# Will this change to a Trainium2 kernel pass its check?

The kernel runs 3 model parts in a row (unet, rnnt, qwen05) on the 8 cores of one Trainium2 chip. It is written with Tile and Bass and kept as a source tree under src/, which a build step joins into one file. The check builds it, runs it in the instruction-level simulator with the race detector on, and compares the outputs with a reference. The source before the change passes.

## The change

~~~diff
--- a/src/common/stream.py
+++ b/src/common/stream.py
@@ -28,14 +28,14 @@
         inst.then_inc(self.gate, 1)
         self.opened += 1
         return self.opened
-    def send(self, groups, gates=()):
+    def send(self, groups, gates=(), depth=RING):
         gates, parts = [*gates] + [self.opened + self.early] * (len(groups) - len(gates)), []
         for gate, group in zip(gates, groups):
             if sum(size(load) for load in group) <= PIECE:
                 parts.append((gate, group))
             else:
                 parts += [(gate, [piece]) for load in group for piece in pieces(load)]
-        done, counts, passed = {}, {}, 0
+        done, counts, passed, sent = {}, {}, 0, []
         with self.tc.tile_critical(done=done):
             for gate, group in parts:
                 if gate > passed:
@@ -43,11 +43,12 @@
                     passed = gate
                 sem = self.ring[self.turn % RING]
                 self.turn += 1
-                if counts.get(sem):
-                    self.queue.wait_ge(sem, counts[sem])
+                if len(sent) >= depth:
+                    self.queue.wait_ge(*sent[-depth])
                 for load in group:
                     self.queue.dma_start(out=load.out, in_=load.source).then_inc(sem, 16)
                 counts[sem] = counts.get(sem, 0) + 16 * len(group)
+                sent.append((sem, counts[sem]))
                 done[(sem, counts[sem])] = [t[:] for t in {load.tensor.name: load.tensor for load in group}.values()]
     def beside(self, loads):
         tensors = {load.tensor.name: load.tensor for load in loads}.values()
--- a/src/qwen05/fold.py
+++ b/src/qwen05/fold.py
@@ -3,7 +3,7 @@
 class Fold(order.Stage):
     def __init__(self, k, p, h, last=False, tiles=(0, 1)):
         self.k, self.p, self.h, self.last, self.tiles = k, p, h, last, tiles
-        self.rows = h.h if 0 in tiles else h.h2
+        self.rows = h.last[tiles[0]]
     def uses(self):
         h = self.h
         return dict(pe=[self.p.fold, *(h.parts[i] for i in self.tiles), h.bank]) | (dict(dve=[h.bank], act=[h.bank]) if self.last else {})
@@ -17,10 +17,14 @@
         if self.last:
             for b, (line, copy) in enumerate(((s.dve, k.nc.vector.tensor_copy), (s.act, k.nc.scalar.copy))):
                 line.wait(s.pe, s.pe.n)
-                s.finished(line, line.up(copy(self.rows[:, cols[b]], h.x[b])), self.rows)
+                s.finished(line, line.up(copy(self.rows[b][h.rows[b], :], h.x[b])), self.rows[b])
     def send(self):
         h = self.h
         if self.last:
             for i in self.tiles:
-                self.k.x.gather([(h.lane + (cf.ROW, cf.MIX)[i], h.slots[i][:], self.rows[16 * i : 16 * i + 16, :])], "R s c -> S (R s) c")
+                moves = []
+                for b, cols in enumerate((slice(0, cf.WIDE), slice(cf.WIDE, cf.C))):
+                    at = h.rows[b].start + 16 * i
+                    moves.append((h.lane + (cf.ROW, cf.MIX)[i], h.slots[i][:, cols], self.rows[b][at : at + 16, :]))
+                self.k.x.gather(moves, "R s c -> S (R s) c")
 
--- a/src/qwen05/norm.py
+++ b/src/qwen05/norm.py
@@ -52,7 +52,7 @@
             act=[x, work.sq, work.scaled, n], pe=[x, work.scaled, k.c.ident, *psum, *k.arena.over(cf.X)], dve=[x, work.sq, work.scaled, n, p.cols, *psum],
             pool=[n, k.c.neg_half])
     def emit(self, s, copies):
-        k, p, x, work, n = self.k, self.p, self.x, self.work, self.work.w
+        k, p, x, work, n = self.k, self.p, self.x, self.work, self.work.w[0:64, :]
         nc, v, ps, twice, at = k.nc, k.nc.vector, k.arena.banks(self.BANK), slice(0, cf.C - cf.FIRST), self.BY_DVE
         s.dve.wait(s.dve, copies[0])
         s.dve.up(v.scalar_tensor_tensor(out=work.sq[:, twice], in0=x[:, twice], scalar=2.0 / cf.C, in1=x[:, twice], op0=ALU.mult, op1=ALU.mult, accum_out=n[:, 1:2]))
--- a/src/qwen05/plan.py
+++ b/src/qwen05/plan.py
@@ -15,8 +15,7 @@
         [self.bank], at = k.arena.over(cf.X), 2 * cf.ROWS * g
         self.span, self.rows = slice(at, at + 2 * cf.ROWS), [slice(at + cf.ROWS * b, at + cf.ROWS * (b + 1)) for b in range(2)]
         self.both, self.x = k.arena.banks(cf.X)[self.span, 0 : cf.WIDE], [k.arena.banks(cf.X)[x, 0 : cf.WIDE] for x in self.rows]
-        self.h2 = put(name("h2"), [cf.ROWS, cf.C], BF16)
-        self.h, self.cols = put(name("h"), [cf.ROWS, cf.C], BF16), put(name("cols"), [128, cf.KT, cf.ROWS], BF16)
+        self.cols, self.h = put(name("cols"), [128, cf.KT, cf.ROWS], BF16), put(name("h"), [cf.ROWS, cf.C], BF16)
         self.sq, self.norm = put(name("sq"), [128, cf.WIDE], BF16), put(name("norm"), [128, 4], F32)
         self.ht = first(name("ht"), [128, 8, cf.KT, cf.ROWS], BF16)
         self.raw = [put(name(f"raw{i}"), [128, cf.HALF], BF16) for i in range(2)]
@@ -29,6 +28,7 @@
         self.mixes, self.mixt = shared(name("mixes"), [cf.ROWS, 8, 128], BF16), put(name("mixt"), [128, 7, cf.ROWS], BF16)
         self.hid = put(name("hid"), [128, 5, cf.HALF], BF16)
         self.part = [put(name(f"part{t}"), [128, cf.C], BF16) for t in range(2)]
+        self.last = [[put(name(f"last{i}{b}"), [128, cf.WIDE], BF16) for b in range(2)] for i in range(2)]
         self.parts = [shared(name(f"parts{t}"), [128, cf.C], BF16) for t in range(2)]
         self.slots = [slots(name(f"slots{t}"), [128, cf.C], BF16) for t in range(2)]
         self.shared = [self.ht, self.mixes, *self.parts, *self.slots]
--- a/src/rnnt/down.py
+++ b/src/rnnt/down.py
@@ -1,13 +1,13 @@
 from src.rnnt import config as cf
 from src.rnnt import project
 def uses(k, p):
-    pair = k.arena.pairs[0]
-    return dict(pe=[p.w_down, p.hid, pair], dve=[pair, p.yrows], act=[pair, p.yrows])
+    psum = k.arena.over(project.BANK)
+    return dict(pe=[p.w_down, p.hid, *psum], dve=[*psum, p.yrows], act=[*psum, p.yrows])
 def emit(k, s, p, hid):
     done = project.products(k, s, p.w_down, [p.hid[:, t, :] for t in range(cf.UP)], [range(cf.UP)], hid)
     copies = []
     for b, (line, copy) in enumerate(((s.dve, k.nc.vector.tensor_copy), (s.act, k.nc.scalar.copy))):
-        line.wait(s.pe, done[b])
+        line.wait(s.pe, done)
         copies.append(line.up(copy(p.yrows[:, project.COLS[b]], project.rows(k)[b])))
     return copies
 
--- a/src/rnnt/plan.py
+++ b/src/rnnt/plan.py
@@ -19,7 +19,7 @@
         group = lambda name, n=1, width=16, dtype=F32: [put(f"r_{name}{g}", [128, n * len(tiles), width], dtype) for g, tiles in enumerate(GROUPS)]
         self.sig, self.cand, self.out, self.fc, self.ig = group("sig", 3), group("cand"), group("out"), group("fc"), group("ig")
         self.trail = group("trail", 1, ROWS, BF16)
-        self.stats, self.mv, self.w = put("r_stats", [64, 2, 6], F32), put("r_mv", [64, 2], F32), put("r_w", [64, 8], F32)
+        self.stats, self.mv, self.w = put("r_stats", [128, 2, 6], F32), put("r_mv", [128, 2], F32), put("r_w", [128, 8], F32)
         self.hn, self.h = put("r_hn", [64, 640], BF16), put("r_h", [128, 5, 64], BF16)
         self.sq, self.scaled = put("r_sq", [64, 640], BF16), put("r_scaled", [64, 640], BF16)
         self.hid = put("r_hid", [128, 10, 64], BF16)
--- a/src/rnnt/project.py
+++ b/src/rnnt/project.py
@@ -4,8 +4,10 @@
 from src.rnnt import config as cf
 ALU, ACTF = mybir.AluOpType, mybir.ActivationFunctionType
 COLS = [slice(b * cf.HALF, (b + 1) * cf.HALF) for b in range(2)]
+BANK = 0
+PARTS = [slice(b * cf.ROWS, (b + 1) * cf.ROWS) for b in range(2)]
 def rows(k):
-    return [k.arena.pairs[0][0 : cf.ROWS, b, 0 : cf.HALF] for b in range(2)]
+    return [k.arena.banks(BANK)[part, 0 : cf.HALF] for part in PARTS]
 def add(k, out, lhs, rhs, start=False):
     return k.nc.tensor.matmul(out, lhsT=lhs, rhs=rhs, start=start, stop=True, skip_group_check=True)
 def bias(k, p, i):
@@ -13,34 +15,33 @@
         mm = add(k, out, k.c.ident[0 : cf.ROWS, 0 : cf.ROWS], p.bias[:, i, COLS[b]])
     return mm
 def seed(k, p, x):
-    with order.section(k, pe=[x, p.bias, k.c.ident, k.arena.pairs[0]]) as s:
+    with order.section(k, pe=[x, p.bias, k.c.ident, *k.arena.over(BANK)]) as s:
         for b, out in enumerate(rows(k)):
             add(k, out, k.c.ident[0 : cf.ROWS, 0 : cf.ROWS], x[0 : cf.ROWS, COLS[b]], start=True)
         s.pe.up(bias(k, p, 0))
 def products(k, s, w, x, groups, ready=None):
     for n, tiles in enumerate(groups):
-        done = []
-        for b, out in enumerate(rows(k)):
-            for t in tiles:
-                if ready and b == 0:
-                    s.pe.wait(*ready[t])
+        for t in tiles:
+            if ready:
+                s.pe.wait(*ready[t])
+            for b, out in enumerate(rows(k)):
                 mm = add(k, out, x[t], w[:, t, COLS[b]])
-            done.append(s.pe.up(mm))
-    return done
+    return s.pe.up(mm)
 def uses(k, p):
-    pair = k.arena.pairs[0]
-    return dict(pe=[p.w_o, *p.trail, pair], act=[pair, p.w, p.hn], dve=[pair, p.stats, p.mv, p.w, p.hn], pool=[p.w, k.c.neg_half])
+    psum = k.arena.over(BANK)
+    return dict(pe=[p.w_o, *p.trail, *psum], act=[*psum, p.w, p.hn], dve=[*psum, p.stats, p.mv, p.w, p.hn], pool=[p.w, k.c.neg_half])
 def emit(k, s, p):
     v, outs = k.nc.vector, rows(k)
-    for b, done in enumerate(products(k, s, p.w_o, p.trails, cf.GROUPS)):
-        s.dve.wait(s.pe, done)
-        s.dve.up(v.bn_stats(out=p.stats[:, b, :], in_=outs[b]))
+    s.dve.wait(s.pe, products(k, s, p.w_o, p.trails, cf.GROUPS))
+    s.dve.wait(s.dve, s.dve.up(v.bn_stats(out=p.stats[:, 0, :], in_=k.arena.banks(BANK)[:, 0 : cf.HALF])))
+    for b in range(2):
+        s.dve.up(v.tensor_copy(p.stats[PARTS[b], 1, :], p.stats[PARTS[1 - b], 0, :]))
     s.dve.own()
     s.dve.wait(s.dve, s.dve.up(v.bn_aggr(out=p.mv[:], in_=p.stats[:])))
     s.pool.wait(s.dve, s.dve.up(v.tensor_scalar(out=p.w[:, 0:1], in0=p.mv[:, 1:2], scalar1=cf.EPS, scalar2=None, op0=ALU.add)))
     s.dve.wait(s.pool, roots.inverse(k, s, p.w[:, 1:2], p.w[:, 0:1]))
     s.act.wait(s.dve, s.dve.up(v.tensor_scalar(
         out=p.w[:, 2:3], in0=p.mv[:, 0:1], scalar1=p.w[:, 1:2], scalar2=-1.0, op0=ALU.mult, op1=ALU.mult)))
-    s.act.up(k.nc.scalar.activation(out=p.hn[:, COLS[1]], in_=outs[1], func=ACTF.Identity, scale=p.w[:, 1:2], bias=p.w[:, 2:3]))
-    s.dve.up(v.tensor_scalar(out=p.hn[:, COLS[0]], in0=outs[0], scalar1=p.mv[:, 0:1], scalar2=p.w[:, 1:2], op0=ALU.subtract, op1=ALU.mult))
+    s.act.up(k.nc.scalar.activation(out=p.hn[:, COLS[1]], in_=outs[1], func=ACTF.Identity, scale=p.w[PARTS[1], 1:2], bias=p.w[PARTS[1], 2:3]))
+    s.dve.up(v.tensor_scalar(out=p.hn[:, COLS[0]], in0=outs[0], scalar1=p.mv[PARTS[0], 0:1], scalar2=p.w[PARTS[0], 1:2], op0=ALU.subtract, op1=ALU.mult))
 
--- a/src/schedule.py
+++ b/src/schedule.py
@@ -30,7 +30,7 @@
         elif stage == "heads":
             send(unet_load.fourth(k, u) + rnnt_load.second(k, r)[:1])
         elif stage == "residual":
-            send(rnnt_load.second(k, r)[1:] + rnnt_load.third(k, r))
+            send(rnnt_load.second(k, r)[1:] + rnnt_load.third(k, r), depth=2)
     def ahead():
         calls = rnnt_layer.ahead(k, r)
         qwen_tables.angles(k, q)
~~~

## Review

The change touches the send ring in src/common/stream.py, PSUM bank use in src/rnnt/project.py and SBUF placement in src/qwen05/plan.py. Which files does src/ hold?

~~~text
$ wc -l src/*
    1 src/NAME
  206 src/build.py
   56 src/common/arena.py
   82 src/common/attend.py
    8 src/common/columns.py
   24 src/common/consts.py
   35 src/common/exchange.py
   12 src/common/fill.py
   35 src/common/groupnorm.py
   29 src/common/kernel.py
    7 src/common/matmul.py
   64 src/common/order.py
    3 src/common/roots.py
   60 src/common/stream.py
    9 src/common/turn.py
    6 src/main.py
   19 src/qwen05/config.py
   31 src/qwen05/down.py
   25 src/qwen05/fold.py
   43 src/qwen05/heads.py
   42 src/qwen05/layer.py
   34 src/qwen05/load.py
   19 src/qwen05/mixed.py
   89 src/qwen05/norm.py
   56 src/qwen05/plan.py
   53 src/qwen05/project.py
   42 src/qwen05/tables.py
   42 src/qwen05/up.py
   14 src/rnnt/config.py
   12 src/rnnt/down.py
   28 src/rnnt/first.py
   24 src/rnnt/layer.py
   23 src/rnnt/load.py
   80 src/rnnt/lstm.py
   30 src/rnnt/plan.py
   45 src/rnnt/project.py
   39 src/rnnt/up.py
   79 src/schedule.py
   18 src/shards.py
   13 src/unet/config.py
   19 src/unet/conv.py
    6 src/unet/enter.py
   22 src/unet/heads.py
   24 src/unet/layer.py
   31 src/unet/leave.py
   33 src/unet/load.py
   59 src/unet/norms.py
   41 src/unet/plan.py
   78 src/unet/project.py
 1850 total
~~~

The listing shows 47 or so source files, with stream.py at 60 lines. How does send in src/common/stream.py pick a semaphore, count it and wait on it before the change, and what do gate, early and RING hold?

~~~text
$ cat -n src/common/stream.py | sed -n '1,60p'
1	from typing import NamedTuple
2	from src.common.arena import BYTES
3	RING = 4
4	PIECE = 340_000
5	class Load(NamedTuple):
6	    tensor: object
7	    out: object
8	    source: object
9	def whole(tensor, source):
10	    return Load(tensor, tensor[:], source)
11	def size(load):
12	    n = BYTES[load.tensor.dtype]
13	    for x in load.out.shape:
14	        n *= x
15	    return n
16	def pieces(load):
17	    n, count = load.out.shape[1], -(-size(load) // PIECE)
18	    step = -(-n // count)
19	    return [Load(load.tensor, load.out[:, x : min(x + step, n)], load.source[:, x : min(x + step, n)]) for x in range(0, n, step)]
20	class Stream:
21	    def __init__(self, k):
22	        self.tc, self.queue = k.tc, k.nc.sync
23	        self.ring = [k.tc.alloc_semaphore(f"load{i}") for i in range(RING)]
24	        self.gate, self.opened, self.turn = k.tc.alloc_semaphore("gate"), 0, 0
25	        self.early = 0
26	        self.other, self.batches = k.nc.scalar, 0
27	    def open(self, inst):
28	        inst.then_inc(self.gate, 1)
29	        self.opened += 1
30	        return self.opened
31	    def send(self, groups, gates=()):
32	        gates, parts = [*gates] + [self.opened + self.early] * (len(groups) - len(gates)), []
33	        for gate, group in zip(gates, groups):
34	            if sum(size(load) for load in group) <= PIECE:
35	                parts.append((gate, group))
36	            else:
37	                parts += [(gate, [piece]) for load in group for piece in pieces(load)]
38	        done, counts, passed = {}, {}, 0
39	        with self.tc.tile_critical(done=done):
40	            for gate, group in parts:
41	                if gate > passed:
42	                    self.queue.wait_ge(self.gate, gate)
43	                    passed = gate
44	                sem = self.ring[self.turn % RING]
45	                self.turn += 1
46	                if counts.get(sem):
47	                    self.queue.wait_ge(sem, counts[sem])
48	                for load in group:
49	                    self.queue.dma_start(out=load.out, in_=load.source).then_inc(sem, 16)
50	                counts[sem] = counts.get(sem, 0) + 16 * len(group)
51	                done[(sem, counts[sem])] = [t[:] for t in {load.tensor.name: load.tensor for load in group}.values()]
52	    def beside(self, loads):
53	        tensors = {load.tensor.name: load.tensor for load in loads}.values()
54	        landed = self.tc.alloc_semaphore(f"load_act{self.batches}")
55	        self.batches += 1
56	        with self.tc.tile_critical(done={(landed, 16 * len(loads)): [t[:] for t in tensors]}):
57	            if self.opened + self.early:
58	                self.other.wait_ge(self.gate, self.opened + self.early)
59	            for load in loads:
60	                self.other.dma_start(out=load.out, in_=load.source).then_inc(landed, 16)
~~~

src/rnnt/project.py is the file whose PSUM placement changes: the change packs both row blocks into bank 0. Which tiles, banks and regions does src/common/arena.py hold?

~~~text
$ cat -n src/common/arena.py | sed -n '1,56p'
1	from concourse import mybir
2	F32, BF16 = mybir.dt.float32, mybir.dt.bfloat16
3	BYTES = {F32: 4, BF16: 2}
4	BANK = 512
5	KB = 1024
6	SIZE = 207 * KB + 512
7	REGIONS = {
8	    "consts": (0, 1.75),
9	    "tables": (1.75, 11.25),
10	    "unet out": (11.25, 12.5),
11	    "unet weights": (12.5, 27.5),
12	    "rnnt rows": (12.5, 15.25),
13	    "qwen first": (15.25, 22.5),
14	    "rnnt weights": (27.5, 109),
15	    "unet gathers": (54, 62),
16	    "unet convs": (62, 68.5),
17	    "qwen weights 1": (27.5, 70.5),
18	    "qwen half 0": (70.75, 97.75),
19	    "qwen shared": (97.75, 109),
20	    "qwen half 1": (109, 141.5),
21	    "unet work": (109, 145.5),
22	    "rnnt work": (109, 141.5),
23	    "rnnt vectors": (145.5, 151.5),
24	    "rnnt state": (165.5, 166.25),
25	    "rnnt out": (22.5, 27.5),
26	    "unet slots": (151.75, 161.75),
27	    "qwen weights 0": (162, 205),
28	    "zeros": (162, 164),
29	    "unet more": (164, 165.5),
30	    "angles": (205, 207.5),
31	    "qwen slots": (162, 190),
32	}
33	class Arena:
34	    def __init__(self, tc):
35	        self.nc = tc.nc
36	        self.slab = self.nc.alloc_sbuf_tensor("arena", [128, SIZE], mybir.dt.uint8)
37	        self.base = self.nc.sbuf_base - SIZE
38	        sizes = {0: 2, 2: 1, 3: 1, 4: 2, 6: 2}
39	        self.psum = {n: self.nc.alloc_psum_tensor(f"banks{n}", [128, count, BANK], F32) for n, count in sizes.items()}
40	        self.pairs = {n // 2: self.psum[n] for n in (0, 4, 6)}
41	    def banks(self, n):
42	        return self.psum[n][:, 0, :] if n in self.psum else self.psum[n - 1][:, 1, :]
43	    def over(self, *banks):
44	        return [t for n, t in self.psum.items() if not banks or {n, n + t.shape[1] - 1} & set(banks)]
45	    def region(self, name):
46	        return Region(self, *(int(kb * KB) for kb in REGIONS[name]))
47	class Region:
48	    def __init__(self, arena, at, end):
49	        self.arena, self.at, self.end = arena, at, end
50	    def __call__(self, name, shape, dtype):
51	        size = BYTES[dtype]
52	        for n in shape[1:]:
53	            size *= n
54	        at, self.at = self.at, self.at + -(-size // 32) * 32
55	        assert at % 32 == 0 and self.at <= self.end, (name, self.at / KB, self.end / KB)
56	        return self.arena.nc.alloc_sbuf_tensor_at(name, list(shape), dtype, offset=self.arena.base + at)
~~~

arena.py lines 7-32 gave the regions and lines 47-56 the bump allocator with an end assertion. Which regions does src/qwen05/plan.py draw from, and in what order are tiles placed there?

~~~text
$ cat -n src/qwen05/plan.py | sed -n '1,56p'
1	from src.common.arena import BF16, F32
2	from src.qwen05 import config as cf
3	class Weights:
4	    def __init__(self, k, i):
5	        put = k.arena.region(f"qwen weights {i}")
6	        self.layer = i
7	        self.q, self.k, self.v = (put(f"q{i}_w{n}", [128, 7, 128], BF16) for n in "qkv")
8	        self.o = put(f"q{i}_wo", [128, 7, cf.C], BF16)
9	        self.gate, self.up = put(f"q{i}_wg", [128, 7, cf.HID], BF16), put(f"q{i}_wu", [128, 7, cf.HID], BF16)
10	        self.down = put(f"q{i}_wd", [128, 5, cf.C], BF16)
11	class Half:
12	    def __init__(self, k, put, first, shared, slots, g):
13	        self.g, self.tiles, self.lane = g, (2 * g, 2 * g + 1), cf.LANES * g
14	        name = lambda n: f"q{'ab'[g]}_{n}"
15	        [self.bank], at = k.arena.over(cf.X), 2 * cf.ROWS * g
16	        self.span, self.rows = slice(at, at + 2 * cf.ROWS), [slice(at + cf.ROWS * b, at + cf.ROWS * (b + 1)) for b in range(2)]
17	        self.both, self.x = k.arena.banks(cf.X)[self.span, 0 : cf.WIDE], [k.arena.banks(cf.X)[x, 0 : cf.WIDE] for x in self.rows]
18	        self.h2 = put(name("h2"), [cf.ROWS, cf.C], BF16)
19	        self.h, self.cols = put(name("h"), [cf.ROWS, cf.C], BF16), put(name("cols"), [128, cf.KT, cf.ROWS], BF16)
20	        self.sq, self.norm = put(name("sq"), [128, cf.WIDE], BF16), put(name("norm"), [128, 4], F32)
21	        self.ht = first(name("ht"), [128, 8, cf.KT, cf.ROWS], BF16)
22	        self.raw = [put(name(f"raw{i}"), [128, cf.HALF], BF16) for i in range(2)]
23	        self.t1 = [put(name(f"t1{i}"), [128, cf.HALF], BF16) for i in range(2)]
24	        self.t2 = [put(name(f"t2{i}"), [128, cf.HALF], BF16) for i in range(2)]
25	        self.q, self.k = put(name("q"), [128, cf.HALF], BF16), put(name("k"), [128, cf.HALF], BF16)
26	        self.vt, self.v = put(name("vt"), [128, cf.HALF], BF16), put(name("v"), [128, 2, 128], BF16)
27	        self.soft = put(name("soft"), [128, 4, 4], F32)
28	        self.mix = [put(name(f"mix{t}"), [128, 128], BF16) for t in range(2)]
29	        self.mixes, self.mixt = shared(name("mixes"), [cf.ROWS, 8, 128], BF16), put(name("mixt"), [128, 7, cf.ROWS], BF16)
30	        self.hid = put(name("hid"), [128, 5, cf.HALF], BF16)
31	        self.part = [put(name(f"part{t}"), [128, cf.C], BF16) for t in range(2)]
32	        self.parts = [shared(name(f"parts{t}"), [128, cf.C], BF16) for t in range(2)]
33	        self.slots = [slots(name(f"slots{t}"), [128, cf.C], BF16) for t in range(2)]
34	        self.shared = [self.ht, self.mixes, *self.parts, *self.slots]
35	class Plan:
36	    def __init__(self, k):
37	        put = k.arena.region("tables")
38	        self.mask, self.perm = put("q_mask", [128, 128], BF16), put("q_perm", [128, 128], BF16)
39	        self.same, self.fold = put("q_same", [128, 16], F32), put("q_fold", [128, 2, cf.ROWS], BF16)
40	        self.cos, self.sin = put("q_cos", [128, cf.T], BF16), put("q_sin", [128, cf.T], BF16)
41	        self.bv = put("q_bv", [128, 2, 128], BF16)
42	        self.rows, self.cols = put("q_rows", [4 + 4 * cf.KT, 128], BF16), put("q_cols", [128, 4 + 4 * cf.KT], F32)
43	        self.gains = self.cols[:, 4:].rearrange("p (n t) -> p n t", t=cf.KT)
44	        put = k.arena.region("angles")
45	        self.angles = [put(f"q_angle{i}", [128, 4, 32], BF16) for i in range(2)]
46	        self.angles4 = [put(f"q_angle4{i}", [128, 4, 4, 32], BF16) for i in range(2)]
47	        places = [k.arena.region(f"qwen half {g}") for g in range(2)]
48	        put = places[1]
49	        self.p = [put(f"q_p{i}", [128, 512], BF16) for i in range(4)]
50	        self.pt = [put(f"q_pt{i}", [128, 512], BF16) for i in range(2)]
51	        self.sg = [put(f"q_sg{i}", [128, cf.HALF], F32) for i in range(2)]
52	        others = [k.arena.region(f"qwen {name}") for name in ("first", "shared", "slots")]
53	        out = k.arena.region("rnnt out")
54	        self.halves = [Half(k, place, *others, g) for g, place in enumerate(places)]
55	        self.out1 = [out(f"q_out1{t}", [128, cf.FIRST], BF16) for t in range(4)]
56	        self.shared = [*self.out1, *(t for h in self.halves for t in h.shared)]
~~~

The listing shows src/qwen05/norm.py at 89 lines, where emit now slices work.w to 64 rows. Which classes are defined there, and where do they use work.w?

~~~text
$ cat -n src/qwen05/norm.py | sed -n '1,80p'
1	from concourse import mybir
2	from src.common import order
3	from src.common import roots
4	from src.common import turn
5	from src.qwen05 import config as cf
6	ALU, ACTF = mybir.AluOpType, mybir.ActivationFunctionType
7	class Norm:
8	    def __init__(self, k, p, h, gain, bank):
9	        self.k, self.p, self.h, self.gain, self.bank = k, p, h, gain, bank
10	    def uses(self):
11	        k, h, psum = self.k, self.h, self.k.arena.over(self.bank)
12	        return dict(pe=[h.h, k.c.ident, *psum], act=[h.bank, h.sq, h.norm, h.h], dve=[h.bank, h.norm, h.h, self.p.cols, *psum], pool=[h.norm, k.c.neg_half])
13	    def step(self, s, step):
14	        v, h, n = self.k.nc.vector, self.h, self.h.norm
15	        if step == 0:
16	            s.act.wait(s.pe, s.pe.n)
17	            s.dve.wait(s.act, s.act.up(self.k.nc.scalar.activation(
18	                out=h.sq[h.span, :], in_=h.both, func=ACTF.Square, scale=cf.C**-0.5, accum_out=n[h.span, 0:1])))
19	            for b in range(2):
20	                s.dve.up(v.tensor_copy(n[h.rows[b], 1:2], n[h.rows[1 - b], 0:1]))
21	            s.dve.own()
22	            s.pool.wait(s.dve, s.dve.up(v.tensor_scalar(
23	                out=n[h.span, 2:3], in0=n[h.span, 0:1], scalar1=n[h.span, 1:2], scalar2=cf.EPS, op0=ALU.add, op1=ALU.add)))
24	            self.rooted = roots.inverse(self.k, s, n[h.span, 3:4], n[h.span, 2:3], h.span.start)
25	        elif step == 1:
26	            s.dve.wait(s.pool, self.rooted)
27	            s.act.wait(s.pool, self.rooted)
28	            scale = [n[rows, 3:4] for rows in h.rows]
29	            self.scaled = [(s.dve, s.dve.up(v.tensor_scalar_mul(h.h[:, 0 : cf.WIDE], h.x[0], scale[0])))]
30	            self.scaled.append((s.act, s.act.up(self.k.nc.scalar.activation(out=h.h[:, cf.WIDE :], in_=h.x[1], func=ACTF.Copy, scale=scale[1]))))
31	        elif step == 2:
32	            for line, count in self.scaled:
33	                s.pe.wait(line, count)
34	            ps = self.k.arena.banks(self.bank)
35	            s.dve.wait(s.pe, s.pe.up(turn.blocks(self.k, ps, [h.h[:, t * 128 : t * 128 + 128] for t in range(cf.KT)], cf.ROWS)))
36	            ps = turn.view(ps, 128, cf.KT * cf.ROWS).rearrange("p (k s) -> p k s", s=cf.ROWS)
37	            gain = self.p.gains[:, self.gain, :].unsqueeze(2).broadcast_to([128, cf.KT, cf.ROWS])
38	            s.finished(s.dve, s.dve.up(v.tensor_tensor(out=h.cols[:], in0=ps, in1=gain, op=ALU.mult)), h.cols)
39	    def send(self):
40	        send(self.k, self.h)
41	def send(k, h, hold=False):
42	    k.x.gather([(h.lane + cf.ROW, h.ht[:].rearrange("p r k s -> p r (k s)"), h.cols[:].rearrange("p k s -> p (k s)"))], "R p f -> S p R f", hold)
43	class First(order.Stage):
44	    BANK = 2
45	    BY_DVE = 384
46	    def __init__(self, k, p, rows, work):
47	        self.k, self.p, self.x, self.work = k, p, rows, work
48	    def uses(self):
49	        k, p, x, work, n = self.k, self.p, self.x, self.work, self.work.w
50	        psum = k.arena.over(self.BANK)
51	        return dict(
52	            act=[x, work.sq, work.scaled, n], pe=[x, work.scaled, k.c.ident, *psum, *k.arena.over(cf.X)], dve=[x, work.sq, work.scaled, n, p.cols, *psum],
53	            pool=[n, k.c.neg_half])
54	    def emit(self, s, copies):
55	        k, p, x, work, n = self.k, self.p, self.x, self.work, self.work.w
56	        nc, v, ps, twice, at = k.nc, k.nc.vector, k.arena.banks(self.BANK), slice(0, cf.C - cf.FIRST), self.BY_DVE
57	        s.dve.wait(s.dve, copies[0])
58	        s.dve.up(v.scalar_tensor_tensor(out=work.sq[:, twice], in0=x[:, twice], scalar=2.0 / cf.C, in1=x[:, twice], op0=ALU.mult, op1=ALU.mult, accum_out=n[:, 1:2]))
59	        s.act.wait(s.dve, copies[0])
60	        s.act.wait(s.act, copies[1])
61	        s.dve.wait(s.act, s.act.up(nc.scalar.activation(out=work.sq[:, twice.stop :], in_=x[:, twice.stop :], func=ACTF.Square, scale=cf.C**-0.5, accum_out=n[:, 0:1])))
62	        s.dve.own()
63	        s.pool.wait(s.dve, s.dve.up(v.tensor_scalar(out=n[:, 2:3], in0=n[:, 0:1], scalar1=n[:, 1:2], scalar2=cf.EPS, op0=ALU.add, op1=ALU.add)))
64	        s.pe.wait(s.dve, copies[0])
65	        s.pe.wait(s.act, copies[1])
66	        for h in p.halves:
67	            mine = k.c.ident[0:64, 32 * h.g : 32 * h.g + 32]
68	            for b, to, part in ((0, 0, slice(0, cf.WIDE)), (1, 0, slice(cf.WIDE, cf.FIRST)), (1, cf.FIRST - cf.WIDE, twice)):
69	                out = h.x[b][:, to : to + part.stop - part.start]
70	                s.pe.up(nc.tensor.matmul(out, lhsT=mine, rhs=x[:, part], start=to == 0, stop=True, skip_group_check=True))
71	        rooted = roots.inverse(k, s, n[:, 3:4], n[:, 2:3])
72	        tiles = [work.scaled[:, t * 128 : t * 128 + 128] for t in range(cf.FIRST // 128)]
73	        s.dve.wait(s.pool, rooted)
74	        s.dve.wait(s.act, copies[1])
75	        s.pe.wait(s.dve, s.dve.up(v.tensor_scalar_mul(work.scaled[:, 0:at], x[:, 0:at], n[:, 3:4])))
76	        turn.blocks(k, ps, tiles[: at // 128], 64)
77	        s.act.wait(s.pool, rooted)
78	        s.pe.wait(s.act, s.act.up(nc.scalar.activation(out=work.scaled[:, at:], in_=x[:, at:], func=ACTF.Copy, scale=n[:, 3:4])))
79	        s.dve.wait(s.pe, s.pe.up(turn.blocks(k, ps, tiles[at // 128 :], 64, at // 2)))
80	        turned = turn.view(ps, 128, cf.FIRST // 2).rearrange("p (k s) -> p k s", s=64)
~~~

qwen05/plan.py sizes depend on constants such as C, WIDE, HALF, KT and ROWS. What values does src/qwen05/config.py give them, so that the region sums can be worked?

~~~text
$ cat -n src/qwen05/config.py | sed -n '1,19p'
1	T = 512
2	C = 896
3	KT = 7
4	HALF = 256
5	ROWS = 32
6	WIDE = 448
7	HEAD = 64
8	HEADS = 7
9	HID = 608
10	HT = ((0, 128), (128, 128), (256, 128), (384, 128), (512, 96))
11	EPS = 1e-6
12	FILL = 6
13	STEP_FILL = (1, 2)
14	WARM = (0, 6, 2, 0)
15	ROW, MIX, PART, LANES = 0, 1, 2, 4
16	OUT = 8
17	FIRST = 640
18	X = 3
19	MASKED = -(2.0**100)
~~~

rnnt/plan.py grows r_stats, r_mv and r_w to 128 partitions in a bump region. What is placed there and with what sizes?

~~~text
$ cat -n src/rnnt/plan.py | sed -n '1,30p'
1	from src.common.arena import BF16, F32
2	from src.rnnt.config import GROUPS, ROWS, VECTORS
3	COUNT = sum(n for _, n in VECTORS)
4	class Plan:
5	    def __init__(self, k):
6	        put = k.arena.region("rnnt weights")
7	        self.w_in, self.w_back = put("r_win", [128, 5, 2560], BF16), put("r_wback", [128, 5, 2560], BF16)
8	        self.w_o = put("r_wo", [128, 5, 640], BF16)
9	        self.w_up, self.w_down = put("r_wup", [128, 5, 1280], BF16), put("r_wdown", [128, 10, 640], BF16)
10	        put = k.arena.region("rnnt vectors")
11	        self.rows, self.cols = put("r_rows", [COUNT, 128], BF16), put("r_cols", [128, COUNT], F32)
12	        self.bias = put("r_bias", [64, 2, 640], BF16)
13	        self.hc = [put("r_h0", [16, 640], BF16), put("r_c0", [16, 640], BF16)]
14	        put = k.arena.region("rnnt rows")
15	        self.yrows = put("r_yrows", [64, 640], BF16)
16	        put = k.arena.region("rnnt work")
17	        state = k.arena.region("rnnt state")
18	        self.state0, self.cell, self.seed = state("r_state0", [128, 80], BF16), state("r_cell", [128, 5, 16], F32), state("r_seed", [128, 20], BF16)
19	        group = lambda name, n=1, width=16, dtype=F32: [put(f"r_{name}{g}", [128, n * len(tiles), width], dtype) for g, tiles in enumerate(GROUPS)]
20	        self.sig, self.cand, self.out, self.fc, self.ig = group("sig", 3), group("cand"), group("out"), group("fc"), group("ig")
21	        self.trail = group("trail", 1, ROWS, BF16)
22	        self.stats, self.mv, self.w = put("r_stats", [64, 2, 6], F32), put("r_mv", [64, 2], F32), put("r_w", [64, 8], F32)
23	        self.hn, self.h = put("r_hn", [64, 640], BF16), put("r_h", [128, 5, 64], BF16)
24	        self.sq, self.scaled = put("r_sq", [64, 640], BF16), put("r_scaled", [64, 640], BF16)
25	        self.hid = put("r_hid", [128, 10, 64], BF16)
26	        self.trails = [t[:, i, :] for t in self.trail for i in range(t.shape[1])]
27	        at, self.col = 0, {}
28	        for name, n in VECTORS:
29	            self.col[name] = self.cols[:, at : at + n]
30	            at += n
~~~

The changed products takes groups from project.emit and down.emit, and ready from down.emit. In which order does src/rnnt/layer.py emit seed, the steps, the projection and the mlp?

~~~text
$ cat -n src/rnnt/layer.py | sed -n '1,24p'
1	from src.common import fill
2	from src.common import order
3	from src.rnnt import config as cf
4	from src.rnnt import down
5	from src.rnnt import first
6	from src.rnnt import lstm
7	from src.rnnt import project
8	from src.rnnt import up
9	def ahead(k, p):
10	    return first.ahead(k, p, cf.AHEAD)
11	def prepare(k, p):
12	    first.prepare(k, p)
13	def steps(k, p, y, yrows, yout):
14	    return lstm.run(k, p, y, yrows, yout)
15	def mlp(k, p, yrows, behind):
16	    project.seed(k, p, yrows)
17	    parts = {}
18	    for uses in (project.uses(k, p), up.uses(k, p), down.uses(k, p), dict(pe=[p.w_in]), behind.uses()):
19	        for line, tensors in uses.items():
20	            parts[line] = parts.get(line, []) + tensors
21	    with order.section(k, dict(pool=[p.w]), **parts) as s:
22	        project.emit(k, s, p)
23	        fill.emit(k, k.arena.banks(6), p.w_in, cf.FILL)
24	        behind.emit(s, down.emit(k, s, p, up.emit(k, s, p)))
~~~

Half regions now hold 1792 bytes more, and cols, h and sq move 3584, 1344 and 1792 bytes lower. Which tiles does First in norm.py write for each half?

~~~text
$ cat -n src/qwen05/norm.py | sed -n '80,89p'
80	        turned = turn.view(ps, 128, cf.FIRST // 2).rearrange("p (k s) -> p k s", s=64)
81	        for h in p.halves:
82	            for lo, hi in ((0, 5), (5, 7)):
83	                gain = p.gains[:, 0, lo:hi].unsqueeze(2).broadcast_to([128, hi - lo, cf.ROWS])
84	                done = s.dve.up(v.tensor_tensor(out=h.cols[:, lo:hi, :], in0=turned[:, 0 : hi - lo, 32 * h.g : 32 * h.g + 32], in1=gain, op=ALU.mult))
85	            s.finished(s.dve, done, h.cols)
86	    def send(self):
87	        for h in self.p.halves:
88	            send(self.k, h, hold=h.g == 1)
89	        self.k.x.gather([(cf.OUT, self.p.out1[t][:], self.x[16 * t : 16 * t + 16, :]) for t in range(4)], "R s c -> S (R s) c")
~~~

Placement in the rnnt work region depends on GROUPS and ROWS. What values does src/rnnt/config.py hold, so that the end of r_hid can be worked against the half 1 tiles?

~~~text
$ cat -n src/rnnt/config.py | sed -n '1,14p'
1	C = 640
2	HALF = 320
3	KT = 5
4	SEQ = 16
5	STEPS = 4
6	ROWS = SEQ * STEPS
7	GROUPS = ((0, 1), (2, 3, 4))
8	BANKS = (3, 4, 5)
9	AHEAD = 76
10	UP = 10
11	EPS = 1e-5
12	FILL = 6
13	BY_DVE = 3
14	VECTORS = (("b_in", 20), ("b_mup", 10), ("g_m", 5), ("b_m", 5))
~~~

The work region ends r_hid at 8768 bytes (2240 groups, 640 trail, 128 stats, mv and w, 1280, 640, 1280, 1280, 1280), so half 1 cols from 8192 may overlap it. fold.py gathers from rows with a view whose tuple now splits in two moves per slot. How does src/common/exchange.py treat the moves and which lane of each is counted?

~~~text
$ cat -n src/common/exchange.py | sed -n '1,35p'
1	from contextlib import contextmanager
2	GROUPS = [list(range(8))]
3	RING, LANES = 3, 11
4	class Exchange:
5	    def __init__(self, k):
6	        self.k, self.rounds = k, []
7	    @contextmanager
8	    def open(self, outs):
9	        with self.k.tc.collective(replica_groups=GROUPS, shared_outs=[t[:] for t in outs], sems=RING + LANES) as self.cc:
10	            yield
11	            for i in range(max(0, len(self.rounds) - RING), len(self.rounds)):
12	                self.read(i)
13	    def read(self, i):
14	        sources = self.rounds[i]
15	        count = self.k.nc.gpsimd.remote_dma_broadcast_local_sem_inc * len(sources)
16	        self.cc.wait_inc(self.cc.sems[i % RING], count, acquire_for_writing=sources, block_collective=True)
17	    def gather(self, moves, pattern, hold=False):
18	        self.round(moves, hold, repeat=pattern)
19	    def scatter(self, moves, pattern):
20	        self.round(moves, rearrange=pattern)
21	    def round(self, moves, hold=False, **pattern):
22	        n, lanes = len(self.rounds), {}
23	        if n >= RING:
24	            self.read(n - RING)
25	        self.rounds.append([src for _, _, src in moves])
26	        for lane, dst, src in moves:
27	            sem, into = self.cc.sems[RING + lane], lanes.setdefault(lane, [0, []])
28	            into[0] += self.cc.remote_dma_broadcast_einops(dst, src, remote_sem=sem, local_sem=self.cc.sems[n % RING], **pattern)
29	            into[1].append(dst)
30	        self.last = lanes
31	        if hold is not None:
32	            self.arrive(hold)
33	    def arrive(self, hold):
34	        for lane, (count, dsts) in self.last.items():
35	            self.cc.wait_inc(self.cc.sems[RING + lane], count, acquire=dsts, block_collective=hold)
~~~

The hazard of start clearing in a shared bank needs facts on the chip. Which docs pages speak of the PSUM start flag and partition placement of matmul outputs?

~~~text
$ grep -rnE 'tile_critical|zero region|pending.zero|start=True|einops|start partition|base partition|quadrant' docs
(library or docs, not printed)
~~~

The docs grep pointed to 01-tensor-engine.md lines 35 and 431-433. Does the changed kernel pass in the simulator, with the rules on destination shapes and the copy width on DVE left open?

## Verdict

1. Stream: by default sent[-4] is the same semaphore and count as before (RING 4, stream.py 44-50). At depth 2 part i waits for part i-2 and the in-order queue waited for i-4 earlier, so counts do not mix.
2. PSUM: the first block stays on partitions 0-63 of bank 0, and the second moves from bank 1 to partitions 64-127 of bank 0. norm.py 67-70 likewise starts matmuls on two row blocks of one bank, so the second seed likely keeps the first.
3. Statistics: bn_stats waits for PE, the copies wait for bn_stats, and own() precedes bn_aggr. DVE's 64-row cross copy was not read and is likely accepted.
4. SBUF: a half takes 19040 bytes; half 1 adds 8192 to reach 27232 of 33280, half 0 has 27648. Both fit.
5. Half 1 cols at 8192-8640 now overlap r_hid at 7488-8768 in one section. PE reads r_hid in down, then norm.py 79 makes DVE wait for a later PE count before line 84 writes cols.
6. Fold: separate last tiles finish at DVE and ACT counts; exchange.py 15 and 28 count two moves. The column-sliced destination weighs most and remains open; it is likely accepted.

Forecast: passes.

## The check

~~~text
tile_stack_unet_rnnt_qwen05.py: 47 modules, 1698 lines
Relative error of output 0 in the simulator: 2.669e-03
Relative error of output 1 in the simulator: 3.640e-03
Relative error of output 2 in the simulator: 4.236e-03
1 passed
~~~

## What the pass rests on

The run passed, so the column-sliced gather and the DVE copy across partitions were accepted. The new self-wait behind bn_stats is a candidate for what the change rests on. How do the lines around it stand in src/rnnt/project.py now?

~~~text
$ cat -n src/rnnt/project.py | sed -n '20,47p'
20	            add(k, out, k.c.ident[0 : cf.ROWS, 0 : cf.ROWS], x[0 : cf.ROWS, COLS[b]], start=True)
21	        s.pe.up(bias(k, p, 0))
22	def products(k, s, w, x, groups, ready=None):
23	    for n, tiles in enumerate(groups):
24	        for t in tiles:
25	            if ready:
26	                s.pe.wait(*ready[t])
27	            for b, out in enumerate(rows(k)):
28	                mm = add(k, out, x[t], w[:, t, COLS[b]])
29	    return s.pe.up(mm)
30	def uses(k, p):
31	    psum = k.arena.over(BANK)
32	    return dict(pe=[p.w_o, *p.trail, *psum], act=[*psum, p.w, p.hn], dve=[*psum, p.stats, p.mv, p.w, p.hn], pool=[p.w, k.c.neg_half])
33	def emit(k, s, p):
34	    v, outs = k.nc.vector, rows(k)
35	    s.dve.wait(s.pe, products(k, s, p.w_o, p.trails, cf.GROUPS))
36	    s.dve.wait(s.dve, s.dve.up(v.bn_stats(out=p.stats[:, 0, :], in_=k.arena.banks(BANK)[:, 0 : cf.HALF])))
37	    for b in range(2):
38	        s.dve.up(v.tensor_copy(p.stats[PARTS[b], 1, :], p.stats[PARTS[1 - b], 0, :]))
39	    s.dve.own()
40	    s.dve.wait(s.dve, s.dve.up(v.bn_aggr(out=p.mv[:], in_=p.stats[:])))
41	    s.pool.wait(s.dve, s.dve.up(v.tensor_scalar(out=p.w[:, 0:1], in0=p.mv[:, 1:2], scalar1=cf.EPS, scalar2=None, op0=ALU.add)))
42	    s.dve.wait(s.pool, roots.inverse(k, s, p.w[:, 1:2], p.w[:, 0:1]))
43	    s.act.wait(s.dve, s.dve.up(v.tensor_scalar(
44	        out=p.w[:, 2:3], in0=p.mv[:, 0:1], scalar1=p.w[:, 1:2], scalar2=-1.0, op0=ALU.mult, op1=ALU.mult)))
45	    s.act.up(k.nc.scalar.activation(out=p.hn[:, COLS[1]], in_=outs[1], func=ACTF.Identity, scale=p.w[PARTS[1], 1:2], bias=p.w[PARTS[1], 2:3]))
46	    s.dve.up(v.tensor_scalar(out=p.hn[:, COLS[0]], in0=outs[0], scalar1=p.mv[PARTS[0], 0:1], scalar2=p.w[PARTS[0], 1:2], op0=ALU.subtract, op1=ALU.mult))
~~~

Whether the race detector demands a semaphore wait between two DVE instructions with a RAW dependency decides the candidate. What do docs/ lines say about same-engine ordering and RaceCondition?

~~~text
$ grep -rnE 'RaceCondition|race detector|same engine|same-engine|no wait between' docs
(library or docs, not printed)
~~~

Whether the self-wait on line 36 is needed stays open. The wait on line 35 spans two engines on bank 0. Does the race detector fire when only that wait is gone?

The changed project.emit puts both column halves of the output product in bank 0 and reads them with one bn_stats over 128 partitions. The wait on line 35 of src/rnnt/project.py, for the PE count that products returns after its last matmul, guards that read. Without it, nothing in lines 33-36 makes DVE wait for the w_o matmuls of the same body. The bn_stats read and the PE writes to bank 0 should then be unordered, a data race between DVE and PE.

~~~diff
--- a/src/rnnt/project.py
+++ b/src/rnnt/project.py
@@ -32,7 +32,7 @@
     return dict(pe=[p.w_o, *p.trail, *psum], act=[*psum, p.w, p.hn], dve=[*psum, p.stats, p.mv, p.w, p.hn], pool=[p.w, k.c.neg_half])
 def emit(k, s, p):
     v, outs = k.nc.vector, rows(k)
-    s.dve.wait(s.pe, products(k, s, p.w_o, p.trails, cf.GROUPS))
+    products(k, s, p.w_o, p.trails, cf.GROUPS)
     s.dve.wait(s.dve, s.dve.up(v.bn_stats(out=p.stats[:, 0, :], in_=k.arena.banks(BANK)[:, 0 : cf.HALF])))
     for b in range(2):
         s.dve.up(v.tensor_copy(p.stats[PARTS[b], 1, :], p.stats[PARTS[1 - b], 0, :]))
~~~

The race detector should report a conflict in PSUM bank 0 between a PE matmul of products and the DVE bn_stats on line 36 of src/rnnt/project.py, with the kernel built without refusal.

~~~text
tile_stack_unet_rnnt_qwen05.py: 47 modules, 1698 lines
E   concourse.bass_interp.WorkerRaceCondition: Worker process crashed during simulation: 1 (exit code 1), 2 (exit code 1), 3 (exit code 1), 4 (exit code 1), 5 (exit code 1), 6 (exit code 1), 7 (exit code 1), 8 (exit code 1)
E   Worker 1 raised bass_rust.PsumBankConflict: PSUM bank conflict (core 0): DVE READ(banks0) and the earlier PE WRITE(banks0) both use PSUM bank 0, partitions 0-31, and nothing orders them: the earlier instruction is PE instruction #839 and engine DVE is only synchronized with PE instructions through #830. Two engines may not access one 2048-byte PSUM bank within the same 32-partition quadrant at the same time, reads included and whether or not their bytes overlap (here partitions 0-63 on PE and 0-127 on DVE): the bank is one single-ported RAM per partition and the hardware does not arbitrate. On trn2 the NEFF runs to completion and NRT reports TRAINIUM_NC_ERROR_TYPE_PSUM_COLLISION (NRT_EXEC_COMPLETED_WITH_ERR, code 1004), a colliding read can return corrupted data and a colliding Activation or DVE write is mostly dropped; measured for every pairing of a PE write, an Activation read or write and a DVE read or write in one block, clean across quadrants and across banks. Order the two with a semaphore wait, or put them on different banks. (neuron-cc's scheduler fences such pairs, in a
E   Prior Instruction I-1975 :  PE Matmult out=[dt.float32@banks0_set:[[1024, 64], [1, 320]]] in=[dt.bfloat16@timed_kernel/r_wo_182_set+2560:[[3200, 128], [1, 320]], dt.bfloat16@timed_kernel/r_trail1_205_set+128:[[192, 128], [1, 64]]] start_tensor_calc=False stop_tensor_calc=True tile_size=(128, 64) tile_position=(0, 0)  layer=timed_kernel
E   Current Instruction I-1977 : DVE BNStats wait:S[pe]>=65 out=[dt.float32@timed_kernel/r_stats_206_set:[[12, 128], [1, 6]]] in=[dt.float32@banks0_set:[[1024, 128], [1, 320]]]  update:S[dve]++1 layer=timed_kernel
E   Prior WRITE AP: PhysicalAccessPattern(ap=[[1024, 64], [1, 320]], offset=0, dtype=dt.float32, dynamic_ap_info=None, memref='banks0', memsetref='banks0_set', shape_register=None, bass_ap=None)
E   Current READ AP: PhysicalAccessPattern(ap=[[1024, 128], [1, 320]], offset=0, dtype=dt.float32, dynamic_ap_info=None, memref='banks0', memsetref='banks0_set', shape_register=None, bass_ap=None)
E   Prior Instruction Traceback:
E     File "test_sim_stack_unet_rnnt_qwen05.py", line 1161, in test_tile_stack_unet_rnnt_qwen05
E       _rtest()
E     File "test_sim_stack_unet_rnnt_qwen05.py", line 867, in test_tile_stack_unet_rnnt_qwen05
E       _ret = tile_stack_unet_rnnt_qwen05_kernel(tc, ins, outs)
E     File "src/main.py:6, in tile_stack_unet_rnnt_qwen05_kernel
E       schedule__run(tc, ins, outs)
E     File "src/schedule.py:73, in schedule__run
E       rnnt_layer__mlp(k, r, u.yrows, columns)
E     File "src/rnnt/layer.py:22, in rnnt_layer__mlp
E       rnnt_project__emit(k, s, p)
E     File "src/rnnt/project.py:35, in rnnt_project__emit
E       rnnt_project__products(k, s, p.w_o, p.trails, rnnt_config__GROUPS)
E     File "src/rnnt/project.py:28, in rnnt_project__products
E       mm = rnnt_project__add(k, out, x[t], w[:, t, rnnt_project__COLS[b]])
E     File "src/rnnt/project.py:12, in rnnt_project__add
E       return k.nc.tensor.matmul(out, lhsT=lhs, rhs=rhs, start=start, stop=True, skip_group_check=True)
E   Current Instruction Traceback:
E     File "test_sim_stack_unet_rnnt_qwen05.py", line 1161, in test_tile_stack_unet_rnnt_qwen05
E       _rtest()
E     File "test_sim_stack_unet_rnnt_qwen05.py", line 867, in test_tile_stack_unet_rnnt_qwen05
E       _ret = tile_stack_unet_rnnt_qwen05_kernel(tc, ins, outs)
E     File "src/main.py:6, in tile_stack_unet_rnnt_qwen05_kernel
E       schedule__run(tc, ins, outs)
E     File "src/schedule.py:73, in schedule__run
E       rnnt_layer__mlp(k, r, u.yrows, columns)
E     File "src/rnnt/layer.py:22, in rnnt_layer__mlp
E       rnnt_project__emit(k, s, p)
E     File "src/rnnt/project.py:36, in rnnt_project__emit
E       s.dve.wait(s.dve, s.dve.up(v.bn_stats(out=p.stats[:, 0, :], in_=k.arena.banks(rnnt_project__BANK)[:, 0 : rnnt_config__HALF])))
E   (The other workers' errors are in this exception's `raised`, and on stderr.)
1 failed
~~~

## Why

In src/rnnt/project.py the change moves the second column half of the product from bank 1 to partitions 64-127 of bank 0, beside the first on partitions 0-63, and one bn_stats on DVE reads both. The DVE wait on line 35, for the PE count raised by the last matmul of products, orders that read behind the w_o matmuls. With only this wait removed, the check reported PsumBankConflict between a PE matmul of r_trail1 and r_wo and that bn_stats; with it, the changed kernel passed. The runs do not isolate the stream depth, the tile overlap, the shared-bank seed, the self-wait or the split gather.

Before the change and in the version that passed, each bn_stats in project.emit stood behind a DVE wait for the PE matmuls into what it reads; without it the run failed.

Read before the verdict: src/common/stream.py:1-60, src/common/arena.py:1-56, src/qwen05/plan.py:1-56, src/qwen05/norm.py:1-80, src/qwen05/config.py:1-19, src/rnnt/plan.py:1-30, src/rnnt/layer.py:1-24, src/qwen05/norm.py:80-89, src/rnnt/config.py:1-14, src/common/exchange.py:1-35.
